# Will this change to a Trainium2 kernel pass its check?

The kernel runs 3 model parts in a row (electra, cnx2, lstm) on the 8 cores of one Trainium2 chip. It is written with Tile and Bass and kept as a source tree under src/, which a build step joins into one file. The check builds it, runs it in the instruction-level simulator with the race detector on, and compares the outputs with a reference. The source before the change passes.

## The change

~~~diff
--- a/src/cnx2/layer.py
+++ b/src/cnx2/layer.py
@@ -2,7 +2,7 @@
 from src.common.exchange import Mail
 from src.common.pe import spin
 def run(env, s, loads):
-    h_mail, y_mail = ([Mail(env, f"c_{n}{h}", renew=h == 0) for h in range(2)] for n in "hy")
+    h_mail, y_mail = ([Mail(env, f"c_{n}{h}", renew=h == 1) for h in range(2)] for n in "hy")
     z_mail = Mail(env, "c_z", renew=True)
     def load(mail):
         env.stream.issue(s, loads.pop(0), gate=(mail.sent, mail.sent.n))
@@ -16,7 +16,7 @@
         prepare.fold_up(env, s, b)
         if b == 0:
             prepare.diagonals(env, s, 1, 2, 5)
-        load(h_mail[0])
+        load(h_mail[1])
         spin(env, s, (1, 0), 3)
         s.need(env.nc.tensor, f"c_wup{b}")
         spin(env, s, (1, 0), 2)
@@ -30,10 +30,8 @@
             prepare.diagonals(env, s, 1, 5, 7)
         response.scale(env, s)
         ffn.down(env, s, b, y_mail)
-        load(y_mail[0])
-        spin(env, s, (3, 1), 2)
-        y_mail[0].sent.hold(env.nc.tensor, y_mail[0].sent.n)
-        spin(env, s, (3, 1), 2)
+        load(y_mail[1])
+        spin(env, s, (3, 1), 3)
         finish.add(env, s, b == 1)
     for h in range(2):
         s.need(env.nc.gpsimd, f"c_y1{h}")
--- a/src/common/views.py
+++ b/src/common/views.py
@@ -5,8 +5,6 @@
     return bass.AP(ap.tensor, ap.offset + start * step, [part, [stride * step, count], [step, width]])
 def spread(ap, count):
     return bass.AP(ap.tensor, ap.offset, [*map(list, ap.ap), [0, count]])
-def same(ap, count):
-    return bass.AP(ap.tensor, ap.offset, [list(ap.ap[0]), [0, count]])
 def repeat(ap, count):
     dims = [list(d) for d in ap.ap]
     return bass.AP(ap.tensor, ap.offset, [dims[0], [0, count], *dims[1:]])
--- a/src/lstm/layer.py
+++ b/src/lstm/layer.py
@@ -9,15 +9,16 @@
 from src.lstm.recur import Recurrence
 Act = mybir.ActivationFunctionType
 PLAN = {
-    4: ["0.project"], 5: ["0.flip", "0.share_x"], 6: ["0.scale", "0.up"], 7: ["0.turn", "0.down0"], 8: ["0.down12", "0.share_parts", "1.project"],
-    9: ["1.flip", "1.share_x", "0.total"], 10: ["0.share_out", "1.scale", "1.up"], 11: ["1.turn", "1.down0", "2.project"],
+    4: ["0.project"], 5: ["0.flip", "0.share_x"], 6: ["0.scale"], 7: ["0.up"], 8: ["0.turn", "0.down0", "1.project"],
+    9: ["1.flip", "1.share_x", "0.down12"], 10: ["0.share_parts", "1.scale", "1.up"], 11: ["2.project", "1.turn"],
 }
-TAIL = ["3.project", "2.flip", "2.share_x", "3.flip", "3.share_x", "1.down12", "1.share_parts", "sqrt", "2.scale", "2.up", "3.scale", "3.up",
+TAIL = ["2.flip", "2.share_x", "3.project", "3.flip", "3.share_x", "0.total", "1.down", "0.share_out", "1.share_parts", "sqrt", "2.scale", "2.up",
+        "3.scale", "3.up",
         "2.turn", "3.turn", "2.down", "2.share_parts", "3.down", "3.share_parts", "1.total", "1.share_out", "2.total", "2.share_out",
         "3.total", "3.share_out"]
 RESIDUAL = {1: 0, 2: 1, 7: 2, 9: 3}
-STORES = {4: "l_y1r", 6: "e_y0all", 11: "l_out0"}
-SPINS = {0: 2, 1: 2, 2: 2, 5: 2, 7: 1, 9: 1}
+STORES = {7: "l_y1r", 8: "e_y0all"}
+SPINS = {0: 2, 1: 2, 2: 2, 3: 1}
 def run(env, s, loads):
     mails = {n: Mail(env, f"l_{n}") for n in ("x0", "x1", "p0", "p1", "p3", "o0", "o1", "o2", "o3")}
     posts = [Post(env, s, g, steps, mails[f"x{g % 2}"], mails[("p0", "p1", "p0", "p3")[g]], mails[f"o{g}"], g == 3) for g, steps in enumerate(TILES)]
@@ -27,17 +28,18 @@
     for i in range(STEPS):
         step(env, s, rec, posts, i, y0)
         if loads:
-            env.stream.issue(s, loads.pop(0), gate=(s.dve, rec.copied))
+            env.stream.issue(s, loads.pop(0), gate=(rec.mails[i % 2].sent, rec.mails[i % 2].sent.n))
         if i in STORES:
             s.done(s.dve, rec.copied, STORES[i])
     assert not loads
     rec.close()
-    rec.mails[(STEPS - 1) % 2].arrived.hold(env.nc.tensor, rec.arrived[STEPS])
     for name in TAIL:
         if name == "sqrt":
             tables.warm(env, s, Act.Sqrt)
-        else:
-            stage(posts, name)
+            continue
+        if name == "3.project":
+            rec.mails[(STEPS - 1) % 2].arrived.hold(env.nc.tensor, rec.arrived[STEPS])
+        stage(posts, name)
     return posts
 def stage(posts, name):
     g, what = name.split(".")
@@ -59,8 +61,6 @@
         for e in (nc.vector, nc.gpsimd):
             rec.mails[(i - 1) % 2].arrived.hold(e, rec.arrived[i])
         next(p for p in posts if i - 1 in p.steps).keep(i - 1)
-    if i == 6:
-        prepare.mlp_gain(env, s, range(9, 12))
     rec.cell(i)
     if i + 1 < STEPS:
         rec.bias(i + 1)
@@ -73,14 +73,14 @@
     if i == 3:
         prepare.mlp_columns(env, s)
         prepare.mlp_bias(env, s)
-        prepare.mlp_mean(env, s, range(0, 6))
-    if i == 4:
-        prepare.mlp_mean(env, s, range(6, 12))
     for name in PLAN.get(i, []):
         stage(posts, name)
     if i in (4, 5):
-        prepare.mlp_gain(env, s, range(3) if i == 4 else range(3, 9))
-    spin(env, s, (3, 1), SPINS.get(i, 0))
+        prepare.mlp_gain(env, s, range(5) if i == 4 else range(5, 12))
+    if i == 6:
+        prepare.mlp_sums(env, s, range(12), (2, 0))
+    if i in SPINS:
+        spin(env, s, (1, (i + 1) % 2), SPINS[i])
     if i < 3:
         rows.turn(env, s, i)
     if i in RESIDUAL:
--- a/src/lstm/plan.py
+++ b/src/lstm/plan.py
@@ -12,7 +12,7 @@
     ("l_h", (128, V), BF16), ("l_hs", (V, 2, 128), BF16),
 ]
 POST_ROWS = [
-    ("l_staged", (27, 128), BF16), ("l_y1r", (128, 3, 768), BF16), ("l_tr", (128, SLOTS, ROWS), BF16), ("l_X", (128, 2, SLOTS, ROWS), BF16), ("l_z", (128, 2, MID), BF16), ("l_mean", (128, MID), F32),
+    ("l_staged", (27, 128), BF16), ("l_y1r", (128, 3, 768), BF16), ("l_tr", (128, SLOTS, ROWS), BF16), ("l_X", (128, 2, SLOTS, ROWS), BF16), ("l_z", (128, 2, MID), BF16), ("l_sums", (128, MID), F32), ("l_zf", (128, MID), F32),
     ("l_hid", (128, 2, 3, ROWS), BF16), ("l_xT", (UNITS // 2, 2, 2, ROWS), BF16), ("l_xs", (128, 2, UNITS), BF16),
 ]
 POST = [
--- a/src/lstm/post.py
+++ b/src/lstm/post.py
@@ -5,7 +5,7 @@
 from src.lstm.config import BATCH, EPS, MID, SLOTS, UNITS, weight_slot
 Act = mybir.ActivationFunctionType
 HALF = UNITS // 2
-RINGS = {"project": (2, 0), "flip": (2, 1), "up": (3, 0), "turn": (2, 1), "down": ((3, 1), (2, 0), (2, 1)), "total": (3, 0)}
+RINGS = {"project": (3, 1), "flip": (2, 1), "up": (3, 0), "turn": (2, 1), "down": ((3, 0), (2, 0), (2, 1)), "total": (3, 1)}
 LAST = {"project": (0, 0), "flip": (0, 1), "up": (1, 0), "turn": (1, 1), "down": ((0, 0), (0, 1), (1, 0)), "total": (1, 1)}
 class Post:
     def __init__(self, env, s, g, steps, x_mail, p_mail, o_mail, last):
@@ -56,42 +56,49 @@
         self.note("kept_read", (s.pe, m))
         s.pe.hold(nc.vector, m)
         self.need(nc.vector, "xres")
-        x = s.dve(nc.vector.tensor_tensor(out=xo, in0=ps, in1=a["l_xres"][0:r, self.ring, :], op=Op.add))
-        s.give(self.banks["project"], s.dve, x)
-        self.note("xo_made", (s.dve, x))
-        s.dve.hold(nc.scalar, x)
-        s.dve.hold(nc.vector, x)
+        self.before("flipped", nc.vector, 2)
         self.before("x_sent", nc.vector, 2)
-        self.before("flipped", nc.scalar, 2)
-        c = s.act(nc.scalar.activation(a["l_xs"][0:r, self.ring, :], xo, Act.Copy))
-        self.note("xs", (s.act, c))
+        x = [s.dve(nc.vector.tensor_tensor(out=out, in0=ps, in1=a["l_xres"][0:r, self.ring, :], op=Op.add)) for out in (a["l_xs"][0:r, self.ring, :], xo)]
+        s.give(self.banks["project"], s.dve, x[1])
+        self.note("xs", (s.dve, x[0]))
+        self.note("xo_made", (s.dve, x[1]))
+        s.dve.hold(nc.vector, x[1])
         st = s.dve(nc.vector.bn_stats(out=a["l_st"][0:r, self.ring, :], in_=xo))
-        self.note("st", (s.dve, st), (s.act, c))
+        self.note("st", (s.dve, st))
         s.done(s.pe, m, "l_hT", "l_tr", "l_wo")
-        s.done(s.act, c, "l_xs", "l_xo")
-        s.done(s.dve, st, "l_xres", "l_xo", "l_st")
+        s.done(s.dve, st, "l_xres", "l_xo", "l_st", "l_xs")
     def flip(self):
-        a, nc, s, r = self.a, self.nc, self.s, self.r
-        ps, xs = s.take(self.banks["flip"]), a["l_xs"][0:r, self.ring, :]
+        a, nc, s, r, n = self.a, self.nc, self.s, self.r, 2 if self.r > BATCH else 4
+        ps, xs, w = s.take(self.banks["flip"]), a["l_xs"][0:r, self.ring, :], UNITS // n
         self.need(nc.tensor, "xs")
-        for h in range(2):
-            mm = transpose(self.env, ps[0:HALF, r * h:r * h + r], xs[:, HALF * h:HALF * h + HALF], a["ident"][0:r, 0:r])
+        for h in range(n):
+            mm = transpose(self.env, ps[0:w, r * h:r * h + r], xs[:, w * h:w * h + w], a["ident"][0:r, 0:r])
         m = s.pe(mm)
         self.note("flipped", (s.pe, m))
-        s.pe.hold(nc.vector, m)
-        self.before("x_sent", nc.vector, 2)
-        c = s.dve(nc.vector.tensor_copy(out=a["l_xT"][:, self.ring, :, 0:r], in_=ps[0:HALF, 0:2 * r].rearrange("p (h r) -> p h r", h=2)))
-        s.give(self.banks["flip"], s.dve, c)
-        self.note("xT", (s.dve, c))
+        s.pe.hold(nc.scalar, m)
+        self.before("x_sent", nc.scalar, 2)
+        out = a["l_xT"][0:w, self.ring, :, :].rearrange("p h r -> p (h r)")[:, 0:n * r]
+        c = s.act(nc.scalar.activation(out, ps[0:w, 0:n * r], Act.Copy))
+        s.give(self.banks["flip"], s.act, c)
+        self.note("xT", (s.act, c))
         s.done(s.pe, m, "l_xs", "ident")
-        s.done(s.dve, c, "l_xT")
+        s.done(s.act, c, "l_xT")
+    def X(self):
+        x = self.a["l_X"][:, self.ring, :, :].rearrange("p s r -> p (s r)")
+        if self.r == BATCH:
+            return x[:, 0:SLOTS * BATCH].rearrange("p (k f) -> p k f", k=3)
+        return x[:, 0:SLOTS * self.r].rearrange("p (s r) -> p s r", s=SLOTS)
     def share_x(self):
         a, env, nc, mail, r, i = self.a, self.env, self.nc, self.x_mail, self.r, self.ring
         self.need(nc.gpsimd, "st")
         self.need(nc.gpsimd, "xT")
         mail.send(env, a["l_stall"][0:r, i, :, :], a["l_st"][0:r, i, :], "repeat", "R p f -> S p R f")
-        for h in range(2):
-            m = mail.send(env, a["l_X"][:, i, 6 * h:6 * h + 6, 0:r], a["l_xT"][:, i, h, 0:r], "repeat", "R (k q) f -> S (q R) k f", k=6, q=16)
+        x, xT = self.X(), a["l_xT"][:, i, :, :].rearrange("p h r -> p (h r)")
+        if r == BATCH:
+            m = mail.send(env, x, xT[0:UNITS // 4, 0:4 * r], "repeat", "R (k q) f -> S (q R) k f", k=3, q=16)
+        else:
+            for h in range(2):
+                m = mail.send(env, x[:, 6 * h:6 * h + 6, :], xT[:, r * h:r * h + r], "repeat", "R (k q) f -> S (q R) k f", k=6, q=16)
         self.note("x", (mail.arrived, m))
         self.note("x_sent", (mail.sent, mail.sent.n))
         env.stream.hold(nc.gpsimd, "l_bmd")
@@ -113,17 +120,23 @@
         ps = s.take(self.banks["up"])[0:r, 0:MID]
         self.need(nc.tensor, "x")
         s.need(nc.tensor, "l_wmup")
+        x = self.X()
         for k in range(SLOTS):
-            mm = nc.tensor.matmul(ps, lhsT=a["l_X"][:, i, k, 0:r], rhs=a["l_wmup"][:, k, :], start=k == 0, stop=k == SLOTS - 1)
+            lhs, w = (x[:, k // 4, BATCH * (k % 4):BATCH * (k % 4) + BATCH], weight_slot(k)) if r == BATCH else (x[:, k, :], k)
+            mm = nc.tensor.matmul(ps, lhsT=lhs, rhs=a["l_wmup"][:, w, :], start=k == 0, stop=k == SLOTS - 1)
         m = s.pe(mm)
         s.pe.hold(nc.vector, m)
         self.need(nc.vector, "scale")
+        s.need(nc.vector, "l_sums")
         self.before("turned", nc.vector, 2)
-        z = s.dve(nc.vector.tensor_scalar_mul(a["l_z"][0:r, i, :], ps, a["l_mv"][0:r, i, 2:3]))
-        s.give(self.banks["up"], s.dve, z)
+        z, mv = a["l_zf"][0:r, :], a["l_mv"][0:r, i, :]
+        m2 = s.dve(nc.vector.scalar_tensor_tensor(out=z, in0=a["l_sums"][0:r, :], scalar=mv[:, 0:1], in1=ps, op0=Op.mult, op1=Op.add))
+        s.give(self.banks["up"], s.dve, m2)
+        s.dve.hold(nc.vector, m2)
+        z = s.dve(nc.vector.tensor_scalar_mul(a["l_z"][0:r, i, :], z, mv[:, 2:3]))
         self.note("z", (s.dve, z))
         s.done(s.pe, m, "l_X", "l_wmup")
-        s.done(s.dve, z, "l_z", "l_mv")
+        s.done(s.dve, z, "l_z", "l_zf", "l_mv", "l_sums")
     def turn(self):
         a, nc, s, r, i = self.a, self.nc, self.s, self.r, self.ring
         ps = s.take(self.banks["turn"])[:, 0:3 * r].rearrange("p (m r) -> p m r", m=3)
@@ -137,13 +150,12 @@
         self.before("hid_read", nc.scalar, 2)
         for m in range(3):
             h = s.act(nc.scalar.activation(a["l_hid"][:, i, m, 0:r], ps[:, m, :], Act.Relu, bias=a["l_bmup"][:, m:m + 1]))
+            self.note(f"hid{m}_", (s.act, h))
         s.give(self.banks["turn"], s.act, h)
-        self.note("hid", (s.act, h))
         s.done(s.pe, mark, "l_z", "ident")
         s.done(s.act, h, "l_hid", "l_bmup")
     def down(self, ns=range(3)):
         a, nc, s, r, i = self.a, self.nc, self.s, self.r, self.ring
-        self.need(nc.tensor, "hid")
         self.env.stream.hold(nc.tensor, "l_wmdown")
         for e in (nc.scalar, nc.vector):
             self.before("p_sent", e, 2)
@@ -151,6 +163,7 @@
             bank = self.banks["down"][n]
             ps = s.take(bank)[0:r, :]
             for m in range(3):
+                self.need(nc.tensor, f"hid{m}_")
                 mm = nc.tensor.matmul(ps, lhsT=a["l_hid"][:, i, m, 0:r], rhs=a["l_wmdown"][:, m, 512 * n:512 * n + 512], start=m == 0, stop=m == 2)
             m = s.pe(mm)
             out = a["l_psend"][0:r, i, 512 * n:512 * n + 512]
--- a/src/lstm/prepare.py
+++ b/src/lstm/prepare.py
@@ -1,8 +1,9 @@
+from concourse import mybir
 from concourse.alu_op_type import AluOpType as Op
 from src.common import columns, fold
 from src.common.arena import BF16
-from src.common.views import same
-from src.lstm.config import BATCH, H, MID, SLOTS, V, weight_slot
+from src.lstm.config import BATCH, MID, SLOTS, V, weight_slot
+Act = mybir.ActivationFunctionType
 def initial(env, s, bank):
     nc, a = env.nc, env.arena
     env.stream.hold(nc.gpsimd, "l_h0")
@@ -37,23 +38,27 @@
     env.stream.hold(nc.tensor, "l_wmup")
     s.need(nc.tensor, "l_colb")
     m = fold.bias(env, s, a["l_wmup"], SLOTS, 3, colb[:, 12:24], col[:, 24:27], a["l_bmup"][:], (3, 1))
-    s.note("l_bmup", (s.dve, m))
-def mlp_mean(env, s, ks):
-    nc, a, colb = env.nc, env.arena, env.arena["l_colb"]
-    ps = (s.take((3, 0)) if ks[0] == 0 else a.banks[3][:, 0, :])[:, 0:MID]
+    s.note("l_bmup", (s.dve, m), (s.pe, s.pe.n))
+    s.done(s.pe, s.pe.n, "l_colb")
+def mlp_gain(env, s, ks):
+    a = env.arena
+    s.need(env.nc.scalar, "l_bmup", "l_colb")
     for k in ks:
-        mm = nc.tensor.matmul(ps, lhsT=same(colb[:, k:k + 1], 128), rhs=a["l_wmup"][:, k, :], start=k == 0, stop=k == SLOTS - 1)
+        w = a["l_wmup"][:, k, :]
+        m = s.act(env.nc.scalar.activation(w, w, Act.Copy, scale=a["l_col"][:, k:k + 1]))
+    s.note("l_wmup", (s.act, m))
+    s.done(s.act, m, "l_wmup", "l_col")
+def mlp_sums(env, s, ks, bank):
+    nc, a = env.nc, env.arena
+    ps = (s.take(bank) if ks[0] == 0 else a.banks[bank[0]][:, bank[1], :])[:, 0:MID]
+    s.need(nc.tensor, "l_wmup")
+    for k in ks:
+        mm = nc.tensor.matmul(ps, lhsT=a["ones"][:], rhs=a["l_wmup"][:, k, :], start=k == 0, stop=k == SLOTS - 1)
     if ks[-1] == SLOTS - 1:
         s.pe.hold(nc.vector, s.pe(mm))
-        m = s.dve(nc.vector.tensor_scalar(out=a["l_mean"][:], in0=ps, scalar1=1.0 / H, scalar2=None, op0=Op.mult))
-        s.give((3, 0), s.dve, m)
-        s.dve.hold(nc.vector, m)
-        s.done(s.pe, s.pe.n, "l_colb")
-def mlp_gain(env, s, ks):
-    a, nc = env.arena, env.nc
-    for k in ks:
-        w = a["l_wmup"][:, k, :]
-        m = s.dve(nc.vector.scalar_tensor_tensor(out=w, in0=w, scalar=a["l_col"][:, k:k + 1], in1=a["l_mean"][:], op0=Op.mult, op1=Op.subtract))
-    s.note("l_wmup", (s.dve, m))
-    s.done(s.dve, m, "l_wmup", "l_col", "l_mean")
+        m = s.dve(nc.vector.tensor_scalar(out=a["l_sums"][:], in0=ps, scalar1=-1.0, scalar2=None, op0=Op.mult))
+        s.give(bank, s.dve, m)
+        s.note("l_sums", (s.dve, m))
+        s.done(s.pe, s.pe.n, "ones", "l_wmup")
+        s.done(s.dve, m, "l_sums")
 
--- a/src/lstm/recur.py
+++ b/src/lstm/recur.py
@@ -7,7 +7,7 @@
 G = 4 * V
 class Recurrence:
     def __init__(self, env, s):
-        self.env, self.s, self.mails = env, s, [Mail(env, f"l_h{i}") for i in range(2)]
+        self.env, self.s, self.mails = env, s, [Mail(env, f"l_h{i}", renew=True) for i in range(2)]
         self.arrived, self.updated = {}, {}
     def bank(self, i):
         return self.env.arena.banks[0][:, i % 2, 0:G]
--- a/src/schedule.py
+++ b/src/schedule.py
@@ -31,8 +31,8 @@
                     lambda i: ((lloads.state(env), cloads.small(env, 1)), (thin("pool", 18, 32),))[i])
         w_in, mlp = lloads.w_in(env), lloads.mlp(env)
         wo, up, md = mlp[0:8], mlp[8:16], mlp[16:19]
-        pauses = [w0[1:] + w1[0:1], w1[1:] + w_in[0:2], w_in[2:6], w_in[6:8] + wo[0:4], wo[4:8] + up[0:4], up[4:8] + lloads.mlp_small(env),
-                  md[0:1], md[1:2], md[2:3]]
+        pauses = [w0[1:] + wo[0:3], w1[0:1] + w_in[0:2], w1[1:] + w_in[2:4], w_in[4:6] + wo[3:5], w_in[6:8] + wo[5:8], [],
+                  lloads.mlp_small(env) + up[0:3], up[3:6], up[6:8], md[0:1], md[1:2], md[2:3]]
         cnx2.run(env, s, pauses)
         posts = lstm.run(env, s, pauses)
         banks = [b[:] for b in env.arena.banks]
~~~

## Review

Which files make up src/, and where do the recurrence and exchange code lie?

~~~text
$ wc -l src/*
    1 src/NAME
  206 src/build.py
   10 src/cnx2/config.py
   70 src/cnx2/conv.py
   72 src/cnx2/ffn.py
   45 src/cnx2/finish.py
   44 src/cnx2/layer.py
   10 src/cnx2/loads.py
   17 src/cnx2/plan.py
   26 src/cnx2/prepare.py
   43 src/cnx2/response.py
   27 src/common/arena.py
   23 src/common/columns.py
   27 src/common/constants.py
   17 src/common/env.py
   28 src/common/exchange.py
   15 src/common/fold.py
   45 src/common/lines.py
   17 src/common/map.py
   23 src/common/norm.py
   10 src/common/pe.py
   34 src/common/stream.py
    6 src/common/tables.py
   12 src/common/views.py
   92 src/electra/attend.py
    8 src/electra/config.py
   73 src/electra/ffn.py
   24 src/electra/layer.py
   43 src/electra/leave.py
   30 src/electra/loads.py
   24 src/electra/plan.py
   62 src/electra/qkv.py
   48 src/electra/rows.py
   10 src/lstm/config.py
   87 src/lstm/layer.py
   31 src/lstm/loads.py
   24 src/lstm/plan.py
  205 src/lstm/post.py
   58 src/lstm/prepare.py
   69 src/lstm/recur.py
   35 src/lstm/rows.py
   13 src/main.py
   44 src/schedule.py
 1808 total
~~~

The listing showed 43 files, among them src/lstm/layer.py with 87 lines. How does the unchanged lstm layer order its steps, stores, spins and post stages?

~~~text
$ cat -n src/lstm/layer.py | sed -n '1,80p'
1	from concourse import mybir
2	from src.common import tables
3	from src.common.exchange import Mail
4	from src.common.pe import spin
5	from src.electra import leave
6	from src.lstm import prepare, rows
7	from src.lstm.config import SLOTS, STEPS, TILES
8	from src.lstm.post import Post
9	from src.lstm.recur import Recurrence
10	Act = mybir.ActivationFunctionType
11	PLAN = {
12	    4: ["0.project"], 5: ["0.flip", "0.share_x"], 6: ["0.scale", "0.up"], 7: ["0.turn", "0.down0"], 8: ["0.down12", "0.share_parts", "1.project"],
13	    9: ["1.flip", "1.share_x", "0.total"], 10: ["0.share_out", "1.scale", "1.up"], 11: ["1.turn", "1.down0", "2.project"],
14	}
15	TAIL = ["3.project", "2.flip", "2.share_x", "3.flip", "3.share_x", "1.down12", "1.share_parts", "sqrt", "2.scale", "2.up", "3.scale", "3.up",
16	        "2.turn", "3.turn", "2.down", "2.share_parts", "3.down", "3.share_parts", "1.total", "1.share_out", "2.total", "2.share_out",
17	        "3.total", "3.share_out"]
18	RESIDUAL = {1: 0, 2: 1, 7: 2, 9: 3}
19	STORES = {4: "l_y1r", 6: "e_y0all", 11: "l_out0"}
20	SPINS = {0: 2, 1: 2, 2: 2, 5: 2, 7: 1, 9: 1}
21	def run(env, s, loads):
22	    mails = {n: Mail(env, f"l_{n}") for n in ("x0", "x1", "p0", "p1", "p3", "o0", "o1", "o2", "o3")}
23	    posts = [Post(env, s, g, steps, mails[f"x{g % 2}"], mails[("p0", "p1", "p0", "p3")[g]], mails[f"o{g}"], g == 3) for g, steps in enumerate(TILES)]
24	    rec, y0 = Recurrence(env, s), leave.Share(env)
25	    tables.warm(env, s, Act.Sigmoid)
26	    rows.gather(env, s)
27	    for i in range(STEPS):
28	        step(env, s, rec, posts, i, y0)
29	        if loads:
30	            env.stream.issue(s, loads.pop(0), gate=(s.dve, rec.copied))
31	        if i in STORES:
32	            s.done(s.dve, rec.copied, STORES[i])
33	    assert not loads
34	    rec.close()
35	    rec.mails[(STEPS - 1) % 2].arrived.hold(env.nc.tensor, rec.arrived[STEPS])
36	    for name in TAIL:
37	        if name == "sqrt":
38	            tables.warm(env, s, Act.Sqrt)
39	        else:
40	            stage(posts, name)
41	    return posts
42	def stage(posts, name):
43	    g, what = name.split(".")
44	    getattr(posts[int(g)], what)()
45	def step(env, s, rec, posts, i, y0):
46	    nc = env.nc
47	    if i == 0:
48	        env.stream.hold(nc.tensor, "l_bin", "l_win", "l_wback")
49	        s.need(nc.tensor, "part", "l_start")
50	        rec.bias(0)
51	        rec.gates_h(0, stop=False)
52	        s.need(nc.tensor, "y1t_first0")
53	        rec.gates_x(0, (0, 1, 2, 6, 7, 8))
54	        s.need(nc.tensor, "y1t_first1")
55	        rec.ready = s.pe(rec.gates_x(0, (3, 4, 5, 9, 10, 11), stop=True))
56	        s.need(nc.tensor, "y1t")
57	    else:
58	        rec.gates_h(i)
59	        for e in (nc.vector, nc.gpsimd):
60	            rec.mails[(i - 1) % 2].arrived.hold(e, rec.arrived[i])
61	        next(p for p in posts if i - 1 in p.steps).keep(i - 1)
62	    if i == 6:
63	        prepare.mlp_gain(env, s, range(9, 12))
64	    rec.cell(i)
65	    if i + 1 < STEPS:
66	        rec.bias(i + 1)
67	        rec.gates_x(i + 1, range(0, 8))
68	    rec.share(i)
69	    if i < 4:
70	        y0.quarter(s, i)
71	    if i + 1 < STEPS:
72	        rec.gates_x(i + 1, range(8, SLOTS))
73	    if i == 3:
74	        prepare.mlp_columns(env, s)
75	        prepare.mlp_bias(env, s)
76	        prepare.mlp_mean(env, s, range(0, 6))
77	    if i == 4:
78	        prepare.mlp_mean(env, s, range(6, 12))
79	    for name in PLAN.get(i, []):
80	        stage(posts, name)
~~~

The listing gave src/lstm/post.py 205 lines. What do the unchanged post stages share_x, scale, up and down wait on and mark?

~~~text
$ cat -n src/lstm/post.py | sed -n '81,160p'
81	        s.pe.hold(nc.vector, m)
82	        self.before("x_sent", nc.vector, 2)
83	        c = s.dve(nc.vector.tensor_copy(out=a["l_xT"][:, self.ring, :, 0:r], in_=ps[0:HALF, 0:2 * r].rearrange("p (h r) -> p h r", h=2)))
84	        s.give(self.banks["flip"], s.dve, c)
85	        self.note("xT", (s.dve, c))
86	        s.done(s.pe, m, "l_xs", "ident")
87	        s.done(s.dve, c, "l_xT")
88	    def share_x(self):
89	        a, env, nc, mail, r, i = self.a, self.env, self.nc, self.x_mail, self.r, self.ring
90	        self.need(nc.gpsimd, "st")
91	        self.need(nc.gpsimd, "xT")
92	        mail.send(env, a["l_stall"][0:r, i, :, :], a["l_st"][0:r, i, :], "repeat", "R p f -> S p R f")
93	        for h in range(2):
94	            m = mail.send(env, a["l_X"][:, i, 6 * h:6 * h + 6, 0:r], a["l_xT"][:, i, h, 0:r], "repeat", "R (k q) f -> S (q R) k f", k=6, q=16)
95	        self.note("x", (mail.arrived, m))
96	        self.note("x_sent", (mail.sent, mail.sent.n))
97	        env.stream.hold(nc.gpsimd, "l_bmd")
98	        xo = a["l_xo"][0:r, self.g, :]
99	        self.note("xo", (self.s.pool, self.s.pool(nc.gpsimd.tensor_tensor(out=xo, in0=xo, in1=a["l_bmd"][0:r, :], op=Op.add))))
100	        mail.close(self.s, ["l_X", "l_stall"], ["l_xT", "l_st"])
101	        self.s.done(self.s.pool, self.s.pool.n, "l_xo", "l_bmd")
102	    def scale(self):
103	        a, nc, s, r, i = self.a, self.nc, self.s, self.r, self.ring
104	        self.need(nc.vector, "x")
105	        root = "act" if self.last or self.g == 2 else "pool"
106	        m = norm.row_scale(self.env, s, a["l_stall"][0:r, i, :, :].rearrange("p r f -> p (r f)"), 8, a["l_mv"][0:r, i, :], EPS, root=root)
107	        self.note("scale", (s.dve if root == "act" else s.pool, m))
108	        s.done(s.dve, s.dve.n, "l_stall", "l_mv")
109	        s.done(s.pool, s.pool.n, "l_mv", "half")
110	        s.done(s.act, s.act.n, "l_mv")
111	    def up(self):
112	        a, nc, s, r, i = self.a, self.nc, self.s, self.r, self.ring
113	        ps = s.take(self.banks["up"])[0:r, 0:MID]
114	        self.need(nc.tensor, "x")
115	        s.need(nc.tensor, "l_wmup")
116	        for k in range(SLOTS):
117	            mm = nc.tensor.matmul(ps, lhsT=a["l_X"][:, i, k, 0:r], rhs=a["l_wmup"][:, k, :], start=k == 0, stop=k == SLOTS - 1)
118	        m = s.pe(mm)
119	        s.pe.hold(nc.vector, m)
120	        self.need(nc.vector, "scale")
121	        self.before("turned", nc.vector, 2)
122	        z = s.dve(nc.vector.tensor_scalar_mul(a["l_z"][0:r, i, :], ps, a["l_mv"][0:r, i, 2:3]))
123	        s.give(self.banks["up"], s.dve, z)
124	        self.note("z", (s.dve, z))
125	        s.done(s.pe, m, "l_X", "l_wmup")
126	        s.done(s.dve, z, "l_z", "l_mv")
127	    def turn(self):
128	        a, nc, s, r, i = self.a, self.nc, self.s, self.r, self.ring
129	        ps = s.take(self.banks["turn"])[:, 0:3 * r].rearrange("p (m r) -> p m r", m=3)
130	        self.need(nc.tensor, "z")
131	        for m in range(3):
132	            mm = transpose(self.env, ps[:, m, :], a["l_z"][0:r, i, 128 * m:128 * m + 128], a["ident"][0:r, 0:r])
133	        mark = s.pe(mm)
134	        self.note("turned", (s.pe, mark))
135	        s.pe.hold(nc.scalar, mark)
136	        s.need(nc.scalar, "l_bmup")
137	        self.before("hid_read", nc.scalar, 2)
138	        for m in range(3):
139	            h = s.act(nc.scalar.activation(a["l_hid"][:, i, m, 0:r], ps[:, m, :], Act.Relu, bias=a["l_bmup"][:, m:m + 1]))
140	        s.give(self.banks["turn"], s.act, h)
141	        self.note("hid", (s.act, h))
142	        s.done(s.pe, mark, "l_z", "ident")
143	        s.done(s.act, h, "l_hid", "l_bmup")
144	    def down(self, ns=range(3)):
145	        a, nc, s, r, i = self.a, self.nc, self.s, self.r, self.ring
146	        self.need(nc.tensor, "hid")
147	        self.env.stream.hold(nc.tensor, "l_wmdown")
148	        for e in (nc.scalar, nc.vector):
149	            self.before("p_sent", e, 2)
150	        for n in ns:
151	            bank = self.banks["down"][n]
152	            ps = s.take(bank)[0:r, :]
153	            for m in range(3):
154	                mm = nc.tensor.matmul(ps, lhsT=a["l_hid"][:, i, m, 0:r], rhs=a["l_wmdown"][:, m, 512 * n:512 * n + 512], start=m == 0, stop=m == 2)
155	            m = s.pe(mm)
156	            out = a["l_psend"][0:r, i, 512 * n:512 * n + 512]
157	            if n == 1:
158	                s.pe.hold(nc.scalar, m)
159	                mark = (s.act, s.act(nc.scalar.activation(out, ps, Act.Copy)))
160	            else:
~~~

Those lines showed up using l_X, l_mv and l_z, and down reading l_hid after a single hid mark. What do the rest of down, the parts, total and share_out stages wait on?

~~~text
$ cat -n src/lstm/post.py | sed -n '160,205p'
160	            else:
161	                s.pe.hold(nc.vector, m)
162	                mark = (s.dve, s.dve(nc.vector.tensor_copy(out=out, in_=ps)))
163	            self.note(f"part{n}_", mark)
164	            s.give(bank, *mark)
165	        self.note("hid_read", (s.pe, m))
166	        s.done(s.pe, s.pe.n, "l_hid", "l_wmdown")
167	        s.done(s.act, s.act.n, "l_psend")
168	        s.done(s.dve, s.dve.n, "l_psend")
169	    def down0(self):
170	        self.down([0])
171	    def down12(self):
172	        self.down([1, 2])
173	    def share_parts(self):
174	        r = self.r
175	        for n in range(3):
176	            self.need(self.nc.gpsimd, f"part{n}_")
177	        m = self.p_mail.send(self.env, self.a["l_precv"][0:r, self.g, :, :], self.a["l_psend"][0:r, self.ring, :], "rearrange", "R p (S f) -> S p R f")
178	        self.note("precv", (self.p_mail.arrived, m))
179	        self.s.done(self.p_mail.arrived, m, "l_precv")
180	        self.note("p_sent", (self.p_mail.sent, self.p_mail.sent.n))
181	        self.s.done(self.p_mail.sent, self.p_mail.sent.n, "l_psend")
182	    def total(self):
183	        a, nc, s, g, r = self.a, self.nc, self.s, self.g, self.r
184	        ps = s.take(self.banks["total"])[0:r, 0:UNITS]
185	        self.need(nc.tensor, "precv")
186	        for k in range(8):
187	            mm = nc.tensor.matmul(ps, lhsT=a["ident"][0:r, 0:r], rhs=a["l_precv"][0:r, g, k, :], start=k == 0, stop=k == 7)
188	        m = s.pe(mm)
189	        s.pe.hold(nc.vector, m)
190	        self.need(nc.vector, "xo")
191	        self.before("o_sent", nc.vector, 2)
192	        self.note("own", (s.dve, s.dve(nc.vector.tensor_tensor(out=a["l_own"][0:r, self.ring, :], in0=ps, in1=a["l_xo"][0:r, g, :], op=Op.add))))
193	        s.give(self.banks["total"], s.dve, s.dve.n)
194	        s.done(s.pe, m, "l_precv", "ident")
195	        s.done(s.dve, s.dve.n, "l_own", "l_xo")
196	    def share_out(self):
197	        r = self.r
198	        self.need(self.nc.gpsimd, "own")
199	        m = self.o_mail.send(self.env, self.a[f"l_out{self.g}"][0:r, :, :], self.a["l_own"][0:r, self.ring, :], "repeat", "R p f -> S p R f")
200	        self.s.done(self.o_mail.arrived, m, f"l_out{self.g}")
201	        self.note("o_sent", (self.o_mail.sent, self.o_mail.sent.n))
202	        self.s.done(self.o_mail.sent, self.o_mail.sent.n, "l_own")
203	    def store(self):
204	        row = BATCH * self.steps[0]
205	        self.nc.sync.dma_start(out=self.env.outs[2][row:row + self.r, :], in_=self.a[f"l_out{self.g}"][0:self.r, :, :].rearrange("p r f -> p (r f)"))
~~~

The rest of post.py showed share_parts waiting on part0_ to part2_ and total on precv and xo. What does Mail do with renew, its sent and arrived counters and its close?

~~~text
$ cat -n src/common/exchange.py | sed -n '1,28p'
1	from src.common.lines import Line
2	ARRIVED = 16
3	class Mail:
4	    def __init__(self, env, name, renew=False):
5	        self.name, self.renew, self.outs = name, renew, []
6	        self.arrived = Line(env.tc, f"{name}_in", ARRIVED, fresh=True)
7	        env.transfers.append(self.arrived)
8	        self.own(env)
9	    def own(self, env):
10	        self.sent = Line(env.tc, f"{self.name}_out{len(self.outs) or ''}", env.nc.gpsimd.remote_dma_broadcast_local_sem_inc)
11	        self.outs.append(self.sent)
12	        env.transfers.append(self.sent)
13	    def send(self, env, dst, src, kind, pattern, **sizes):
14	        if self.renew and self.sent.n:
15	            self.own(env)
16	        env.nc.gpsimd.remote_dma_broadcast_einops(dst, src, self.arrived.sem, self.sent.sem, sizes=sizes or None, **{kind: pattern})
17	        self.arrived.n += ARRIVED
18	        self.sent.n += self.sent.step
19	        return self.arrived.n
20	    def close(self, s, dst, src):
21	        s.done(self.arrived, self.arrived.n, *dst)
22	        for sent in self.outs:
23	            s.done(sent, sent.n, *src)
24	def hello(env, s):
25	    a, mail = env.arena, Mail(env, "hello")
26	    s.need(env.nc.gpsimd, "half")
27	    mail.send(env, a["hello"][:].rearrange("p (r f) -> p r f", f=1), a["half"][0:1, 0:1], "repeat", "R p f -> S p R f")
28	    mail.close(s, ["hello"], ["half"])
~~~

Exchange lines 13 to 15 showed renew opening a new sent Line from the second send on. How does the recurrence send, share, copy, bias and close with its two mails?

~~~text
$ cat -n src/lstm/recur.py | sed -n '1,69p'
1	from concourse import mybir
2	from concourse.alu_op_type import AluOpType as Op
3	from src.common.arena import BF16
4	from src.common.exchange import Mail
5	from src.lstm.config import BATCH, CT, SLOTS, V, XK, weight_slot
6	Act = mybir.ActivationFunctionType
7	G = 4 * V
8	class Recurrence:
9	    def __init__(self, env, s):
10	        self.env, self.s, self.mails = env, s, [Mail(env, f"l_h{i}") for i in range(2)]
11	        self.arrived, self.updated = {}, {}
12	    def bank(self, i):
13	        return self.env.arena.banks[0][:, i % 2, 0:G]
14	    def gates(self, i, lhs, w, slots, start=False, stop=False):
15	        ps = self.bank(i)
16	        for c in slots:
17	            for j in range(CT):
18	                mm = self.env.nc.tensor.matmul(ps[BATCH * j:BATCH * j + BATCH, :].rearrange("p (g v) -> p g v", g=4), lhsT=lhs(c),
19	                                               rhs=w(c)[:, :, V * j:V * j + V], start=start and c == 0, stop=stop and c == slots[-1])
20	        return mm
21	    def bias(self, i):
22	        a = self.env.arena
23	        self.s.take((0, i % 2))
24	        return self.gates(i, lambda c: a["part"][:], lambda c: a["l_bin"][:], [0], start=True)
25	    def gates_x(self, i, slots, stop=False):
26	        a = self.env.arena
27	        return self.gates(i, lambda c: a["y1t"][:, c % XK, BATCH * i:BATCH * i + BATCH], lambda c: a["l_win"][:, c, :, :], slots, stop=stop)
28	    def gates_h(self, i, stop=True):
29	        a, nc = self.env.arena, self.env.nc
30	        if i in self.arrived:
31	            self.mails[(i - 1) % 2].arrived.hold(nc.tensor, self.arrived[i])
32	        mm = self.gates(i, lambda c: a["l_hT"][:, i, BATCH * c:BATCH * c + BATCH], lambda c: a["l_wback"][:, weight_slot(c), :, :], range(SLOTS), stop=stop)
33	        self.ready = self.s.pe(mm) if stop else None
34	    def cell(self, i):
35	        s, nc, a = self.s, self.env.nc, self.env.arena
36	        ps, gc, m2 = self.bank(i), a["l_gc"], a["l_m"]
37	        iff, o = a["l_if"][:, i % 2, :], a["l_o"][:, i % 2, :]
38	        s.pe.hold(nc.scalar, self.ready)
39	        s.act(nc.scalar.activation(gc[:, 0:V], ps[:, 2 * V:3 * V], Act.Tanh))
40	        m = s.act(nc.scalar.activation(iff, ps[:, 0:2 * V], Act.Sigmoid))
41	        s.act.hold(nc.vector, m)
42	        p = s.dve(nc.vector.tensor_tensor(out=m2[:], in0=iff, in1=gc[:], op=Op.mult))
43	        s.give((0, i % 2), s.act, s.act(nc.scalar.activation(o, ps[:, 3 * V:4 * V], Act.Sigmoid)))
44	        s.dve.hold(nc.vector, p)
45	        u = s.dve(nc.vector.tensor_tensor(out=gc[:, V:2 * V], in0=m2[:, 0:V], in1=m2[:, V:2 * V], op=Op.add))
46	        s.dve.hold(nc.scalar, u)
47	        t = s.act(nc.scalar.activation(a["l_tc"][:], gc[:, V:2 * V], Act.Tanh))
48	        s.act.hold(nc.vector, t)
49	        self.updated[i] = s.dve(nc.vector.tensor_tensor(out=a["l_h"][:], in0=o, in1=a["l_tc"][:], op=Op.mult))
50	    def share(self, i):
51	        env, s, nc, a = self.env, self.s, self.env.nc, self.env.arena
52	        pt, hs, mail = s.take((1, i % 2)).bitcast(BF16)[0:V, 0:128], a["l_hs"][:, i % 2, :], self.mails[i % 2]
53	        s.dve.hold(nc.tensor, self.updated[i])
54	        m = s.pe(nc.tensor.transpose(pt, a["l_h"][:], a["ident"][:]))
55	        s.pe.hold(nc.vector, m)
56	        mail.sent.hold(nc.vector, mail.sent.n)
57	        m = s.dve(nc.vector.tensor_copy(out=hs, in_=pt))
58	        s.give((1, i % 2), s.dve, m)
59	        s.dve.hold(nc.gpsimd, m)
60	        self.copied = m
61	        dst = a["l_hT"][:, i + 1, :].rearrange("p (k f) -> p k f", k=3)
62	        self.arrived[i + 1] = mail.send(env, dst, hs, "repeat", "R (k q) f -> S (q R) k f", k=3, q=16)
63	    def close(self):
64	        s = self.s
65	        s.done(s.pe, s.pe.n, "l_hT", "l_wback", "l_win", "y1t", "l_bin", "part", "l_h")
66	        s.done(s.act, s.act.n, "l_if", "l_o", "l_gc", "l_tc")
67	        s.done(s.dve, s.dve.n, "l_if", "l_o", "l_gc", "l_m", "l_tc", "l_h", "l_hs")
68	        for mail in self.mails:
69	            mail.close(s, ["l_hT"], ["l_hs"])
~~~

recur.py lines 54 to 62 showed share using bank (1, i % 2) and holding the last sent Line. In the cnx2 layer the change drops the tensor engine's hold on y_mail[0].sent. What does ffn.py do around its up, down and sent holds?

~~~text
$ cat -n src/cnx2/ffn.py | sed -n '1,72p'
1	from concourse import mybir
2	from concourse.alu_op_type import AluOpType as Op
3	from src.cnx2.config import COL, HK, KT, MT, OWN, PAD, POS, WIN
4	from src.common.pe import zero
5	from src.common.views import windows
6	Act = mybir.ActivationFunctionType
7	UP = ((3, 0), (3, 1), (0, 0))
8	def up(env, s, b):
9	    nc, a, pe, act, dve = env.nc, env.arena, s.pe, s.act, s.dve
10	    s.need(nc.tensor, f"c_wup{b}", "ones", "zeros")
11	    for k in range(KT if b == 0 else 0):
12	        zero(env, s.take((k // 2, k % 2)))
13	    ps = [s.take(bank)[:, PAD:PAD + POS] for bank in UP]
14	    hall = [a[f"c_hall{h}"][:].rearrange("p r (k t) -> p r k t", k=HK) for h in range(2)]
15	    def part(m, h):
16	        for i in range(HK):
17	            k = HK * h + i
18	            mm = nc.tensor.matmul(ps[m].rearrange("p (r t) -> p r t", t=OWN), lhsT=a[f"c_wup{b}"][:, k, 128 * m:128 * m + 128],
19	                                  rhs=hall[h][:, :, i, :], start=k == 0, stop=k == KT - 1)
20	        return mm
21	    s.need(nc.tensor, "c_hall0")
22	    part(0, 0)
23	    part(1, 0)
24	    s.need(nc.tensor, "c_hall1")
25	    marks = [pe(part(0, 1)), pe(part(1, 1))]
26	    part(2, 0)
27	    marks.append(pe(part(2, 1)))
28	    for m in range(MT):
29	        pe.hold(nc.scalar, marks[m])
30	        g = act(nc.scalar.activation(a["c_hid"][:, m, :], ps[m], Act.Gelu_apprx_tanh, bias=a[f"c_bup{b}"][:, m:m + 1]))
31	        s.give(UP[m], act, g)
32	        act.hold(nc.vector, g)
33	        q = dve(nc.vector.scalar_tensor_tensor(out=a["c_junk"][:, m, :], in0=a["c_hid"][:, m, :], scalar=1.0, in1=a["c_hid"][:, m, :], op0=Op.mult, op1=Op.mult, accum_out=a["c_ssq"][:, m:m + 1]))
34	    s.note("c_ssq", (dve, q))
35	    s.note("c_hid", (act, g))
36	    s.done(pe, pe.n, "c_hall0", "c_hall1", f"c_wup{b}")
37	    s.done(act, g, f"c_bup{b}")
38	    s.done(dve, dve.n, "c_junk", "c_ssq")
39	def down(env, s, b, mail):
40	    nc, a, pe, act, dve = env.nc, env.arena, s.pe, s.act, s.dve
41	    ps = [s.take((k // 2, k % 2)) for k in range(KT)]
42	    w, evac, ls = a[f"c_wdown{b}"], [], a[f"c_col{b}"][:, COL["ls"]:COL["ls"] + KT]
43	    env.stream.hold(nc.tensor, f"c_wdown{b}")
44	    s.need(nc.tensor, "c_hid_0")
45	    for k in range(KT):
46	        nc.tensor.matmul(ps[k][:, PAD:PAD + POS], lhsT=w[:, 0, 128 * k:128 * k + 128], rhs=a["c_hid"][:, 0, :], start=True, stop=False)
47	    s.need(nc.tensor, "c_hid_1", "c_hid_2")
48	    for e in (nc.scalar, nc.vector):
49	        mail[0].sent.hold(e, mail[0].sent.n)
50	        mail[1].sent.hold(e, mail[1].sent.n)
51	    for k in range(KT):
52	        for m in (1, 2):
53	            mm = nc.tensor.matmul(ps[k][:, PAD:PAD + POS], lhsT=w[:, m, 128 * k:128 * k + 128], rhs=a["c_hid"][:, m, :], start=False, stop=m == 2)
54	        mark = pe(mm)
55	        src = windows(ps[k], 0, OWN, 8, WIN)
56	        dst = a["c_send"][:, k // HK, :, :].rearrange("p s (k t) -> p s k t", k=HK)[:, :, k % HK, :]
57	        if k % 2 == 0:
58	            pe.hold(nc.scalar, mark)
59	            evac.append((act, act(nc.scalar.activation(dst, src, Act.Copy, scale=ls[:, k:k + 1]))))
60	        else:
61	            pe.hold(nc.vector, mark)
62	            evac.append((dve, dve(nc.vector.tensor_scalar_mul(dst, src, ls[:, k:k + 1]))))
63	        s.give((k // 2, k % 2), *evac[k])
64	        if k % HK == HK - 1:
65	            h = k // HK
66	            for line, m in evac[-2:]:
67	                line.hold(nc.gpsimd, m)
68	            arrived = mail[h].send(env, a["c_recv"][:, h, :, :], a["c_send"][:, h, :, :].rearrange("p s f -> p (s f)"), "rearrange", "R p (S f) -> S p R f")
69	            s.note(f"c_recv{h}", (mail[h].arrived, arrived))
70	    s.done(pe, pe.n, f"c_wdown{b}", "c_hid")
71	    s.done(act, act.n, "c_send", f"c_col{b}")
72	    s.done(dve, dve.n, "c_send", f"c_col{b}")
~~~

ffn.py closed the sent waits: ffn.py lines 48 to 50 precede the next y send, which lines 66 to 68 order behind both evacuations. The change drops l_mean and adds l_sums and l_zf. Where does map.py place each tile?

~~~text
$ grep -rnE . src/common/map.py
1:from src.cnx2 import plan as cnx2
2:from src.common import constants
3:from src.common.arena import TOTAL
4:from src.electra import plan as electra
5:from src.lstm import plan as lstm
6:def place(a):
7:    small = a.stack(0, constants.PLAN + cnx2.CONSTS + cnx2.SHARED + lstm.CONSTS)
8:    weights = a.stack(small, electra.WEIGHTS)
9:    assert a.stack(small, lstm.MLP + lstm.POST_ROWS) <= weights
10:    kept = a.stack(weights, electra.KEPT + cnx2.MAIL + cnx2.KEPT)
11:    state = a.stack(kept, lstm.STATE)
12:    bridge = a.stack(state, electra.CONSTS + electra.BRIDGE)
13:    work = max(a.stack(bridge, electra.FRONT), a.stack(bridge, electra.BACK), a.stack(state, cnx2.WORK))
14:    cweights = a.stack(work, cnx2.WEIGHTS)
15:    assert a.stack(work, lstm.POST) <= cweights
16:    end = a.stack(cweights, lstm.RECUR + lstm.STORED)
17:    assert end <= TOTAL
~~~

map.py line 9 asserts that MLP plus POST_ROWS fits inside electra WEIGHTS, and line 15 that POST fits under cnx2 WEIGHTS; the change adds a tile to POST_ROWS. How large are the lstm lists?

~~~text
$ grep -rnE . src/lstm/plan.py
1:from src.common.arena import BF16, F32
2:from src.lstm.config import BATCH, H, MID, ROWS, SLOTS, STEPS, UNITS, V
3:RECUR = [("l_win", (128, SLOTS, 4, UNITS), BF16), ("l_wback", (128, SLOTS, 4, UNITS), BF16)]
4:MLP = [("l_wmup", (128, SLOTS, MID), BF16), ("l_wmdown", (128, 3, H), BF16), ("l_wo", (128, SLOTS, UNITS), BF16)]
5:CONSTS = [
6:    ("l_bin", (128, 4, UNITS), BF16), ("l_bo", (128, UNITS), BF16), ("l_bmd", (128, UNITS), BF16), ("l_stage", (27, 128), BF16),
7:    ("l_col", (128, 27), F32), ("l_colb", (128, 27), BF16), ("l_bmup", (128, 3), F32),
8:]
9:STATE = [
10:    ("l_h0", (BATCH, H), BF16), ("l_h0p", (BATCH, H), BF16), ("l_c0", (128, V), BF16), ("l_hT", (128, STEPS + 1, SLOTS * BATCH), BF16),
11:    ("l_if", (128, 2, 2 * V), F32), ("l_o", (128, 2, V), F32), ("l_gc", (128, 2 * V), F32), ("l_m", (128, 2 * V), F32), ("l_tc", (128, V), F32),
12:    ("l_h", (128, V), BF16), ("l_hs", (V, 2, 128), BF16),
13:]
14:POST_ROWS = [
15:    ("l_staged", (27, 128), BF16), ("l_y1r", (128, 3, 768), BF16), ("l_tr", (128, SLOTS, ROWS), BF16), ("l_X", (128, 2, SLOTS, ROWS), BF16), ("l_z", (128, 2, MID), BF16), ("l_mean", (128, MID), F32),
16:    ("l_hid", (128, 2, 3, ROWS), BF16), ("l_xT", (UNITS // 2, 2, 2, ROWS), BF16), ("l_xs", (128, 2, UNITS), BF16),
17:]
18:POST = [
19:    ("l_xres", (128, 2, UNITS), F32), ("l_xo", (128, 4, UNITS), F32),
20:    ("l_st", (128, 2, 6), F32), ("l_stall", (128, 2, 8, 6), F32), ("l_mv", (128, 2, 8), F32),
21:    ("l_psend", (128, 2, H), BF16), ("l_precv", (128, 4, 8, UNITS), BF16),
22:    ("l_own", (128, 2, UNITS), BF16), ("l_out2", (128, 8, UNITS), BF16), ("l_out3", (128, 8, UNITS), BF16),
23:]
24:STORED = [(f"l_out{g}", (128, 8, UNITS), BF16) for g in range(2)]
~~~

lstm/plan.py lists the MLP and POST_ROWS shapes. What are the electra WEIGHTS?

~~~text
$ grep -rnE . src/electra/plan.py
1:from src.common.arena import BF16, F32
2:from src.electra.config import D, E, HEADS, KEEP
3:WEIGHTS = [
4:    ("e_wqk", (128, 4, 128), BF16), ("e_wv", (128, 4, 64), BF16), ("e_wo", (64, HEADS, D), BF16),
5:    ("e_wup", (128, 4, 2048), BF16), ("e_wdown", (128, 16, D), BF16),
6:    ("e_brow", (128, 2048), BF16),
7:]
8:CONSTS = [
9:    ("e_bqk", (128, 1), BF16), ("e_bqk32", (128, 1), F32), ("e_bv", (64, 1), BF16), ("e_bv32", (64, 1), F32),
10:    ("e_vec", (KEEP, 6, D), BF16),
11:    ("e_res", (KEEP, D), BF16), ("e_stage", (16, 128), BF16), ("col_a", (128, 16), F32),
12:]
13:BRIDGE = [
14:    ("e_mixT", (64, 648), BF16), ("e_mixR", (64, HEADS, KEEP), BF16), ("e_x1", (KEEP, D), F32), ("e_bias", (KEEP, D), F32), ("e_mv", (KEEP, 8), F32),
15:]
16:FRONT = [
17:    ("e_x", (128, 5, D), BF16), ("e_xT", (128, 4, 640), BF16), ("e_qT", (64, 640), BF16), ("e_kT", (64, 640), BF16),
18:    ("e_v", (128, 5, E), BF16), ("e_p", (128, 2, 640), BF16), ("e_pT", (128, 2, 5, 128), BF16), ("e_max", (128, 8), F32), ("e_sum", (128, 8), F32),
19:]
20:BACK = [
21:    ("e_t", (KEEP, D), F32), ("e_stats", (KEEP, 24), F32), ("e_nx", (KEEP, D), BF16),
22:    ("e_nT", (128, 4, KEEP), BF16), ("e_hid", (128, 16, KEEP), BF16),
23:]
24:KEPT = [("e_y0", (KEEP, D), BF16), ("e_y0all", (KEEP, HEADS, D), BF16)]
~~~

The two plans give the lists; the sizes hang on constants such as MID, ROWS and SLOTS. What values do the constants have, in the config files?

~~~text
$ grep -rnE '^[A-Z][A-Z_0-9, ]* = [^{]|WEIGHT|def weight_slot|return \(|return k|TOTAL|def stack|at \+=|off' src
src/main.py:3:ALL = ("core_a", "core_b", "hbm")
src/electra/config.py:1:ROWS, D, HEADS, E, FF = 640, 512, 8, 64, 2048
src/electra/config.py:2:CORES = 8
src/electra/config.py:3:A_ROWS, B_ROWS, HALO = 32, 48, 3
src/electra/config.py:4:WIN = B_ROWS + 2 * HALO
src/electra/config.py:5:KEEP = WIN + A_ROWS
src/electra/config.py:6:TILES = ROWS // 128
src/electra/config.py:7:EPS = 1e-5
src/electra/config.py:8:ORDER = (2, 3, 4, 0, 1)
src/electra/rows.py:8:HALF = D // 2
src/electra/plan.py:3:WEIGHTS = [
src/electra/plan.py:8:CONSTS = [
src/electra/plan.py:13:BRIDGE = [
src/electra/plan.py:16:FRONT = [
src/electra/plan.py:20:BACK = [
src/electra/plan.py:24:KEPT = [("e_y0", (KEEP, D), BF16), ("e_y0all", (KEEP, HEADS, D), BF16)]
src/electra/ffn.py:8:HALF = D // 2
src/electra/ffn.py:9:GROUP = 4
src/electra/ffn.py:10:BANKS = ((3, 0), (3, 1), (1, 0), (1, 1))
src/electra/attend.py:9:A_AT = 392
src/electra/qkv.py:6:AHEAD = 4
src/cnx2/config.py:1:POS, CH, HID = 384, 768, 3072
src/cnx2/config.py:2:OWN, HALO = 48, 3
src/cnx2/config.py:3:WIN = OWN + 2 * HALO
src/cnx2/config.py:4:KT, MT = CH // 128, 3
src/cnx2/config.py:5:TAPS = 7
src/cnx2/config.py:6:EPS, GRN_EPS = 1e-6, 1e-6
src/cnx2/config.py:8:COLS = 72
src/cnx2/config.py:9:HK = KT // 2
src/cnx2/config.py:10:PAD = HALO
src/cnx2/plan.py:3:WEIGHTS = [(f"c_{n}{b}", s, BF16) for b in range(2) for n, s in (
src/cnx2/plan.py:5:CONSTS = [(f"c_{n}{b}", s, d) for b in range(2) for n, s, d in (
src/cnx2/plan.py:7:SHARED = [("c_xb", (128, KT, WIN), BF16)]
src/cnx2/plan.py:8:WORK = [
src/cnx2/plan.py:16:MAIL = [("c_hall0", (128, 8, HK * OWN), BF16), ("c_hall1", (128, 8, HK * OWN), BF16)]
src/cnx2/plan.py:17:KEPT = [("c_y1", (128, 2, HK * OWN), BF16), ("y1all", (128, 2, 8, HK * OWN), BF16), ("y1t", (128, KT, POS), BF16)]
src/cnx2/conv.py:8:HALF = HK * OWN
src/cnx2/finish.py:4:PART = HK * WIN
src/cnx2/ffn.py:7:UP = ((3, 0), (3, 1), (0, 0))
src/common/norm.py:4:STAT = 6
(88 lines in all)
~~~

Sizes: MLP 9216+9216+4608 and POST_ROWS at most 22016 stay under WEIGHTS 46592, likely closed. Open: tiles 0 and 2 share mail p0, and the change moves 0.total's wait into TAIL. The p0 hazard needs the tile sizes and step groups. What do TILES, ROWS, MID and weight_slot equal in src/lstm/config.py?

~~~text
$ grep -rnE . src/lstm/config.py
1:STEPS, BATCH, H = 12, 32, 1536
2:UNITS, CT, V = 192, 4, 48
3:SLOTS = 12
4:XK = 6
5:MID = 384
6:TILES = (range(0, 4), range(4, 8), range(8, 11), range(11, 12))
7:ROWS = 128
8:EPS = 1e-5
9:def weight_slot(c):
10:    return 3 * (c % CT) + c // CT
~~~

TILES showed tile 0 as steps 0 to 3, tile 2 as 8 to 10 and ROWS 128, which closes the size question. The unread norm.py and the semaphore supply stay open. Does the check report tile 2's increments on the shared p0 counter against tile 0's wait?

## Verdict

1. The change regroups loads, renews the recurrence mails, moves the mean correction into l_sums and l_zf, and moves 0.share_parts from step 8 to 10 and 0.total from step 9 to TAIL.
2. Memory: MLP 23040 plus POST_ROWS 22016 is 45056 bytes, under electra WEIGHTS 46592. Closed.
3. Send counters: in cnx2 and lstm, renew gives each gated send its own Line; the non-renewed y_mail[0] is held (ffn.py 48 to 50) before its next send. Closed.
4. Packing: with 32 rows, k=3 and weight_slot match recur.py lines 61 to 62 and 32. Closed.
5. p0 outweighs the rest: post.py 177 and 185 use one arrival counter for tiles 0 and 2 (layer.py 23). Before, the tensor engine met the wait at step 9, ahead of the later recurrence sends that every peer needs. Now it stands after 3.flip. A peer's 2.share_parts needs this core's x2 and x3, whose sends need 2.flip and 3.flip, not 0.total. Another peer's tile 0 arrival here is not ordered before it either, so tile 2 increments can meet tile 0's wait. It likely fires.
6. Open, weighed lower: mean column in norm.py, semaphore supply.

Forecast: semaphore race.

## The check

~~~text
tile_stack_electra_cnx2_lstm.py: 41 modules, 1658 lines
E   concourse.bass_interp.WorkerRaceCondition: Worker process crashed during simulation: 1 (exit code 1), 2 (exit code 1), 3 (exit code 1), 4 (exit code 1), 5 (exit code 1), 6 (exit code 1), 7 (exit code 1), 8 (exit code 1)
E   Worker 1 raised bass_rust.SemaphoreRace: core 4 (I-3946) increments semaphore 152:l_p0_in from 18 to 20 and is ordered neither after PE's earlier waits for it nor after every update those waits counted: on hardware it may be what one of them saw instead.
E   (The other workers' errors are in this exception's `raised`, and on stderr.)
1 failed
~~~

## Finding the cause

The check named semaphore 152 l_p0_in and PE's waits, so the shared p0 arrival counter did fire. Does check.log print which instructions the race joins, or any semaphore shortage?

~~~text
$ grep -rnE 'l_p0_in|I-3946|layer.py|post.py|semaphores left|out of sem|fresh' check.log
32:bass_rust.SemaphoreRace: core 0 (I-3946) increments semaphore 152:l_p0_in from 16 to 18 and is ordered neither after PE (I-3778)'s wait for it >= 16 nor after core 6 (I-3578) (incremented it to 2), core 5 (I-3578) (incremented it to 4), core 3 (I-3578) (incremented it to 6), core 1 (I-3578) (incremented it to 8), co
48:bass_rust.SemaphoreRace: core 4 (I-3946) increments semaphore 152:l_p0_in from 18 to 20 and is ordered neither after PE's earlier waits for it nor after every update those waits counted: on hardware it may be what one of them saw instead.
64:bass_rust.SemaphoreRace: core 0 (I-3946) increments semaphore 152:l_p0_in from 18 to 20 and is ordered neither after PE's earlier waits for it nor after every update those waits counted: on hardware it may be what one of them saw instead.
80:bass_rust.SemaphoreRace: core 0 (I-3946) increments semaphore 152:l_p0_in from 18 to 20 and is ordered neither after PE's earlier waits for it nor after every update those waits counted: on hardware it may be what one of them saw instead.
96:bass_rust.SemaphoreRace: core 0 (I-3946) increments semaphore 152:l_p0_in from 18 to 20 and is ordered neither after PE's earlier waits for it nor after every update those waits counted: on hardware it may be what one of them saw instead.
112:bass_rust.SemaphoreRace: core 0 (I-3946) increments semaphore 152:l_p0_in from 18 to 20 and is ordered neither after PE's earlier waits for it nor after every update those waits counted: on hardware it may be what one of them saw instead.
128:bass_rust.SemaphoreRace: core 0 (I-3946) increments semaphore 152:l_p0_in from 18 to 20 and is ordered neither after PE's earlier waits for it nor after every update those waits counted: on hardware it may be what one of them saw instead.
144:bass_rust.SemaphoreRace: core 0 (I-3946) increments semaphore 152:l_p0_in from 18 to 20 and is ordered neither after PE's earlier waits for it nor after every update those waits counted: on hardware it may be what one of them saw instead.
159:E   Worker 1 raised bass_rust.SemaphoreRace: core 4 (I-3946) increments semaphore 152:l_p0_in from 18 to 20 and is ordered neither after PE's earlier waits for it nor after every update those waits counted: on hardware it may be what one of them saw instead.
~~~

Where does src/ name the p mails or the p_mail attribute, now that the changed kernel is there?

~~~text
$ grep -rnE 'p_mail|"p[0-3]"|Mail\(|fresh' src
src/electra/leave.py:32:        self.env, self.mail = env, Mail(env, "e_y0")
src/electra/attend.py:13:    mail = Mail(env, "e_mix")
src/cnx2/layer.py:5:    h_mail, y_mail = ([Mail(env, f"c_{n}{h}", renew=h == 1) for h in range(2)] for n in "hy")
src/cnx2/layer.py:6:    z_mail = Mail(env, "c_z", renew=True)
src/common/lines.py:3:    def __init__(self, tc, name, step=1, fresh=False):
src/common/lines.py:4:        self.sem, self.step, self.n, self.name = tc.alloc_semaphore(name, fresh=fresh), step, 0, name
src/common/exchange.py:6:        self.arrived = Line(env.tc, f"{name}_in", ARRIVED, fresh=True)
src/common/exchange.py:25:    a, mail = env.arena, Mail(env, "hello")
src/lstm/recur.py:10:        self.env, self.s, self.mails = env, s, [Mail(env, f"l_h{i}", renew=True) for i in range(2)]
src/lstm/layer.py:23:    mails = {n: Mail(env, f"l_{n}") for n in ("x0", "x1", "p0", "p1", "p3", "o0", "o1", "o2", "o3")}
src/lstm/layer.py:24:    posts = [Post(env, s, g, steps, mails[f"x{g % 2}"], mails[("p0", "p1", "p0", "p3")[g]], mails[f"o{g}"], g == 3) for g, steps in enumerate(TILES)]
src/lstm/post.py:11:    def __init__(self, env, s, g, steps, x_mail, p_mail, o_mail, last):
src/lstm/post.py:14:        self.x_mail, self.p_mail, self.o_mail = x_mail, p_mail, o_mail
src/lstm/post.py:190:        m = self.p_mail.send(self.env, self.a["l_precv"][0:r, self.g, :, :], self.a["l_psend"][0:r, self.ring, :], "rearrange", "R p (S f) -> S p R f")
src/lstm/post.py:191:        self.note("precv", (self.p_mail.arrived, m))
src/lstm/post.py:192:        self.s.done(self.p_mail.arrived, m, "l_precv")
src/lstm/post.py:193:        self.note("p_sent", (self.p_mail.sent, self.p_mail.sent.n))
src/lstm/post.py:194:        self.s.done(self.p_mail.sent, self.p_mail.sent.n, "l_psend")
~~~

The log showed I-3578 sends of several cores raising l_p0_in in steps of 2, and I-3946 taking it past 16 unordered with PE's I-3778 wait; it printed no shortage. The grep showed p mails in lines 23 and 24 of src/lstm/layer.py. Does a counter for tile 2 alone pass the check?

The message names l_p0_in: I-3946 takes it from 16 to 18 with no order after PE's wait (I-3778, count 16). Line 24 of src/lstm/layer.py gives tiles 0 and 2 one Mail, p0, and share_parts in post.py sends each through p_mail, so tile 2's sends add to the counter that 0.total waits on. The change moved 0.total from PLAN step 9 to TAIL, behind 3.share_x. At step 9 the wait stood before the later recurrence sends, which every peer's tail needs. Now a peer's 2.share_parts needs this core's x2 and x3, whose sends do not depend on 0.total, and it is not ordered after the other peers' tile 0 arrivals here either.

~~~diff
--- a/src/lstm/layer.py
+++ b/src/lstm/layer.py
@@ -20,8 +20,8 @@
 STORES = {7: "l_y1r", 8: "e_y0all"}
 SPINS = {0: 2, 1: 2, 2: 2, 3: 1}
 def run(env, s, loads):
-    mails = {n: Mail(env, f"l_{n}") for n in ("x0", "x1", "p0", "p1", "p3", "o0", "o1", "o2", "o3")}
-    posts = [Post(env, s, g, steps, mails[f"x{g % 2}"], mails[("p0", "p1", "p0", "p3")[g]], mails[f"o{g}"], g == 3) for g, steps in enumerate(TILES)]
+    mails = {n: Mail(env, f"l_{n}") for n in ("x0", "x1", "p0", "p1", "p2", "p3", "o0", "o1", "o2", "o3")}
+    posts = [Post(env, s, g, steps, mails[f"x{g % 2}"], mails[f"p{g}"], mails[f"o{g}"], g == 3) for g, steps in enumerate(TILES)]
     rec, y0 = Recurrence(env, s), leave.Share(env)
     tables.warm(env, s, Act.Sigmoid)
     rows.gather(env, s)
~~~

With one Mail for each tile, l_p0_in receives tile 0's sends alone, so its wait has a single set of increments and the semaphore race should go. The kernel likely passes; the remaining doubts are the supply of fresh semaphore ids and the mean column in norm.py, which was not read.

~~~text
tile_stack_electra_cnx2_lstm.py: 41 modules, 1658 lines
Relative error of output 0 in the simulator: 4.167e-03
Relative error of output 1 in the simulator: 5.171e-03
Relative error of output 2 in the simulator: 6.088e-03
1 passed
~~~

## Why

In the changed src/lstm/layer.py tiles 0 and 2 still share the Mail p0, so both tiles' parts raise l_p0_in, while 0.share_parts moved from step 8 to step 10 and 0.total, whose PE wait counts tile 0's parts, from step 9 to TAIL, behind 3.share_x. The x sends of tiles 2 and 3 thus no longer stand behind that wait. The check raised SemaphoreRace: I-3946 took l_p0_in from 16 to 18, ordered neither after PE's wait for 16 nor after the updates listed with it. With p2 as tile 2's own Mail and no other edit, the check passed. The runs do not isolate the two moves. The shared counter held with these stages at steps 8 and 9, and failed with them at step 10 and in TAIL, where separate counters held.

Read before the verdict: src/lstm/layer.py:1-80, src/lstm/post.py:81-160, src/lstm/post.py:160-205, src/common/exchange.py:1-28, src/lstm/recur.py:1-69, src/cnx2/ffn.py:1-72.
